# Will this change to a Trainium2 kernel pass its check?

The kernel runs 3 model parts in a row (f5, fnetb, gmlpl) on the 8 cores of one Trainium2 chip. It is written with Tile and Bass and kept as a source tree under src/, which a build step joins into one file. The check builds it, runs it in the instruction-level simulator with the race detector on, and compares the outputs with a reference. The source before the change passes.

## The change

~~~diff
--- a/src/f5/config.py
+++ b/src/f5/config.py
@@ -5,6 +5,6 @@
 EPS = 1e-6
 SCALE = 0.125
 PER_CORE = D // CORES
-WARM_FIRST, WARM_TURN, WARM_MIX, WARM_NORM, WARM_TOKENS = 16, 24, 8, 9, 10
-WARM_STEP = 5
+WARM_FIRST, WARM_TURN, WARM_MIX, WARM_NORM, WARM_TOKENS = 16, 24, 8, 8, 10
+WARM_STEP = 3
 
--- a/src/f5/front.py
+++ b/src/f5/front.py
@@ -27,9 +27,9 @@
     first.scale_by_act(2)
     first.scale(1)
     first.scale(3)
-    modulate.add_one(nc, s, early)
     first.finish(4)
     spread = rope.spread(nc, s, b)
+    modulate.add_one(nc, s, early)
     first.scale(5)
     first.scale(4)
     s.wait(nc.tensor, early.ready)
--- a/src/f5/rope.py
+++ b/src/f5/rope.py
@@ -13,7 +13,7 @@
     marks = []
     for t, two in enumerate((b.cos2, b.sin2)):
         src = b.cs[:, t, :, :].unsqueeze(3).unsqueeze(2).broadcast_to([128, KT, 2, 32, 2])
-        marks.append(s.up("pool", nc.gpsimd.tensor_copy(two[:, :, :].rearrange("p a (h i u) -> p a h i u", h=2, u=2), src)))
+        marks.append(s.up("act", nc.scalar.copy(two[:, :, :].rearrange("p a (h i u) -> p a h i u", h=2, u=2), src)))
     return marks
 def turn(nc, arena, s, b, consts, marks):
     for t, two in enumerate((b.cos2, b.sin2)):
@@ -22,8 +22,8 @@
             out = spare(arena, 2 + 3 * t + a // 2)[:, (a % 2) * 128 : (a % 2) * 128 + 128]
             last = nc.tensor.transpose(out, two[:, 2 * (2 - a // 2) + a % 2, :], consts.eye)
     s.up("pe", last)
-    s.keep(b.cs[:, :, :, :], by="pool")
-    s.keep(b.cos2[:, :, :], b.sin2[:, :, :], by="pe pool")
+    s.keep(b.cs[:, :, :, :], by="act")
+    s.keep(b.cos2[:, :, :], b.sin2[:, :, :], by="pe act")
 def take(nc, arena, s, b, bank, free=None):
     t, j = (bank - 2) // 3, (bank - 2) % 3
     dst = (b.cosT, b.sinT)[t][:, :].rearrange("p (c b i) -> p b c i", b=BLOCKS, i=BLOCK)[:, j]
--- a/src/fnetb/stages.py
+++ b/src/fnetb/stages.py
@@ -36,7 +36,7 @@
         if i == 0:
             stream.together(vectors.load(f, ins, 1))
             stream.hold()
-            stream.load(weights[0][6:] + up[:2] + down[:1])
+            stream.load(weights[0][6:] + up[:2])
             stream.hold(2)
             stream.load(up[2:])
             fed(k, i)
@@ -58,9 +58,9 @@
                 vectors.spread(nc, arena, s, f, consts)
             keep_warm(nc, arena, sections, consts, 6, WARM_SPREAD)
             stream.hold()
-            stream.load(down[1:2])
+            stream.load(down[:1])
             stream.hold(2)
-            stream.load(down[2:])
+            stream.load(down[1:])
             value_weights(stream, g, ins, me)
             small_loads(stream, g, own, ins, me)
             stream.hold(3)
~~~

## Review

The change moves the rotary spread copies from the pool engine to the act engine, moves modulate.add_one, lowers warm-up counts and reorders weight loads. Which files make up src/?

~~~text
$ wc -l src/*
    1 src/NAME
  206 src/build.py
   33 src/common/arena.py
   26 src/common/columns.py
   48 src/common/consts.py
   69 src/common/exchange.py
   25 src/common/norm.py
   28 src/common/pieces.py
   43 src/common/section.py
   37 src/common/stream.py
   21 src/common/warm.py
  129 src/f5/attention.py
    9 src/f5/config.py
   32 src/f5/ffn.py
   48 src/f5/front.py
   48 src/f5/ln1.py
   27 src/f5/loads.py
   51 src/f5/modulate.py
   32 src/f5/norm2.py
   31 src/f5/oproj.py
   38 src/f5/plan.py
   98 src/f5/project.py
   34 src/f5/rope.py
   55 src/f5/stages.py
   18 src/f5/tail.py
    7 src/fnetb/config.py
   29 src/fnetb/ffn.py
   22 src/fnetb/layer.py
   11 src/fnetb/loads.py
   28 src/fnetb/mix.py
   27 src/fnetb/norm1.py
   30 src/fnetb/norm2.py
   17 src/fnetb/partial.py
   27 src/fnetb/plan.py
   67 src/fnetb/stages.py
   15 src/fnetb/tables.py
   19 src/fnetb/vectors.py
    7 src/gmlpl/config.py
   51 src/gmlpl/gate.py
   19 src/gmlpl/loads.py
   19 src/gmlpl/norm.py
   17 src/gmlpl/plan.py
   52 src/gmlpl/project.py
   45 src/gmlpl/stages.py
   22 src/gmlpl/tables.py
   20 src/gmlpl/total.py
   16 src/main.py
    9 src/outputs.py
   39 src/schedule.py
 1802 total
~~~

The listing gives the files of src/, with front.py at 48 lines and rope.py at 34. What order do the instructions of src/f5/front.py take around modulate.add_one and rope.spread?

~~~text
$ cat -n src/f5/front.py | sed -n '1,48p'
1	from src.common.warm import warm
2	from src.f5 import modulate, rope
3	from src.f5.config import WARM_FIRST, WARM_TURN
4	from src.f5.ln1 import FirstNorm
5	SPARE = 384
6	def near(nc, arena, s, b, consts):
7	    consts.fill(nc, s)
8	    out = arena.bank(0, modulate.NEAR, at=SPARE)
9	    s.wait(nc.tensor, modulate.silu_cond(nc, s, b, consts, arena.bank16(1, 1, at=2 * SPARE)))
10	    mark = modulate.product(nc, s, b, b.w_near, modulate.NEAR, out)
11	    modulate.rows(nc, s, consts, b.near_part, arena.bank(1, 128, rows=modulate.NEAR, at=SPARE), b.near_rows, modulate.copy(nc, s, out, b.near_part, mark))
12	    s.keep(b.w_near[:, :], b.silu16[:, :], b.cond[:, :], by="pe act")
13	    s.keep(b.half[:, :], b.silu[:, :], b.near_rows[:, :], by="act")
14	    s.keep(b.near_part[:, :], *arena.banks(0), by="pe act")
15	def run(nc, arena, s, b, consts, early):
16	    turned = early.transpose(nc, s, arena.bank16(0, early.n, at=2 * SPARE + 32), consts)
17	    first = FirstNorm(nc, arena, s, b, consts)
18	    first.stats(0)
19	    first.stats_by_act(1)
20	    early.copy(nc, s, turned)
21	    first.stats(2)
22	    first.scale_by_act(0)
23	    first.stats(3)
24	    first.finish(1)
25	    first.stats_by_act(4)
26	    first.stats(5)
27	    first.scale_by_act(2)
28	    first.scale(1)
29	    first.scale(3)
30	    modulate.add_one(nc, s, early)
31	    first.finish(4)
32	    spread = rope.spread(nc, s, b)
33	    first.scale(5)
34	    first.scale(4)
35	    s.wait(nc.tensor, early.ready)
36	    warm(nc, arena, consts, 0, WARM_FIRST, cols=128, at=SPARE)
37	    for a, n in ((0, WARM_TURN), (1, 2), (3, 2), (5, 2), (2, 0)):
38	        first.turn(a)
39	        if n:
40	            warm(nc, arena, consts, 0, n, cols=128, at=SPARE)
41	    mod = modulate.total(nc, s, b, consts, arena.bank(1, modulate.NEAR, at=SPARE), b.near, 0, early.col("b_mod", 0, modulate.NEAR))
42	    last = first.turn(4, {1: mod})
43	    s.at(last, *arena.banks(0))
44	    rope.turn(nc, arena, s, b, consts, spread)
45	    first.keep()
46	    s.at(mod, b.mod[:, :])
47	    s.keep(b.near[:, :, :], consts.raw[:, :], consts.all[:, :], *arena.banks(*range(2, 8)), by="pe")
48	    s.keep(early.rows[:, :], early.cols[:, :], by="pe act dve pool")
~~~

Which waits and marks surround the two copies in rope.spread, and who reads cos2 and sin2 afterwards?

~~~text
$ cat -n src/f5/rope.py | sed -n '1,34p'
1	from concourse import mybir
2	from src.f5.config import BLOCK, BLOCKS, CORES, KT, T
3	ALU, ACTF = mybir.AluOpType, mybir.ActivationFunctionType
4	HALF = T // 2
5	BY_DVE = (2, 3)
6	def by_position(x):
7	    return x.rearrange("p (c b i) -> p c b i", b=BLOCKS, i=BLOCK)
8	def by_row(x):
9	    return x.rearrange("p (b c i) -> p c b i", b=BLOCKS, i=BLOCK)
10	def spare(arena, bank):
11	    return arena.bank16(bank, 256, at=768)
12	def spread(nc, s, b):
13	    marks = []
14	    for t, two in enumerate((b.cos2, b.sin2)):
15	        src = b.cs[:, t, :, :].unsqueeze(3).unsqueeze(2).broadcast_to([128, KT, 2, 32, 2])
16	        marks.append(s.up("pool", nc.gpsimd.tensor_copy(two[:, :, :].rearrange("p a (h i u) -> p a h i u", h=2, u=2), src)))
17	    return marks
18	def turn(nc, arena, s, b, consts, marks):
19	    for t, two in enumerate((b.cos2, b.sin2)):
20	        s.wait(nc.tensor, marks[t])
21	        for a in range(KT):
22	            out = spare(arena, 2 + 3 * t + a // 2)[:, (a % 2) * 128 : (a % 2) * 128 + 128]
23	            last = nc.tensor.transpose(out, two[:, 2 * (2 - a // 2) + a % 2, :], consts.eye)
24	    s.up("pe", last)
25	    s.keep(b.cs[:, :, :, :], by="pool")
26	    s.keep(b.cos2[:, :, :], b.sin2[:, :, :], by="pe pool")
27	def take(nc, arena, s, b, bank, free=None):
28	    t, j = (bank - 2) // 3, (bank - 2) % 3
29	    dst = (b.cosT, b.sinT)[t][:, :].rearrange("p (c b i) -> p b c i", b=BLOCKS, i=BLOCK)[:, j]
30	    src = spare(arena, bank).rearrange("p (c i) -> p c i", c=CORES)
31	    if bank in BY_DVE:
32	        return s.up("dve", nc.vector.tensor_copy(dst, src))
33	    s.wait(nc.scalar, free)
34	    return s.up("act", nc.scalar.copy(dst, src))
~~~

The listing gives src/common/section.py 43 lines, likely the home of up, wait and keep. How do s.up, s.wait and s.keep count and guard, and does each engine have its own semaphore?

~~~text
$ cat -n src/common/section.py | sed -n '1,43p'
1	from contextlib import contextmanager
2	LINES = ("pe", "act", "dve", "pool", "dma")
3	class Section:
4	    def __init__(self, sems):
5	        self.sems, self.count, self.done, self.kept = sems, dict.fromkeys(sems, 0), {}, []
6	    def up(self, line, ins, *final):
7	        step = 16 if line == "dma" else 1
8	        self.count[line] += step
9	        ins.then_inc(self.sems[line], step)
10	        mark = (self.sems[line], self.count[line])
11	        if final:
12	            self.done.setdefault(mark, []).extend(final)
13	        return mark
14	    def wait(self, engine, *marks):
15	        for mark in marks:
16	            if mark is not None:
17	                engine.wait_ge(*mark)
18	    def at(self, mark, *tensors):
19	        self.done.setdefault(mark, []).extend(tensors)
20	    def keep(self, *tensors, by):
21	        self.kept.append((tensors, by))
22	    def close(self):
23	        for line, n in self.count.items():
24	            if n:
25	                self.done.setdefault((self.sems[line], n), [])
26	        for tensors, by in self.kept:
27	            for line in by.split():
28	                if self.count[line]:
29	                    self.done[(self.sems[line], self.count[line])].extend(tensors)
30	class Sections:
31	    def __init__(self, tc):
32	        self.tc, self.turn = tc, dict.fromkeys(LINES, 0)
33	        self.sems = {line: [tc.alloc_semaphore(f"{line}_{i}") for i in range(2)] for line in LINES}
34	    @contextmanager
35	    def open(self, name, lines):
36	        sems = {}
37	        for line in lines.split():
38	            sems[line] = self.sems[line][self.turn[line] % 2]
39	            self.turn[line] += 1
40	        s = Section(sems)
41	        with self.tc.tile_critical(name=name, done=s.done):
42	            yield s
43	            s.close()
~~~

The listing gives src/common/stream.py 37 lines, likely the home of hold, load and together. How does the stream order weight loads, and what does a hold wait for?

~~~text
$ cat -n src/common/stream.py | sed -n '1,37p'
1	RING = 8
2	class Stream:
3	    def __init__(self, tc):
4	        self.tc, self.n = tc, 0
5	        self.ring = [tc.alloc_semaphore(f"load_{i}") for i in range(RING)]
6	        self.pace, self.steps = tc.alloc_semaphore("pace"), 0
7	        self.sent, self.sends = tc.alloc_semaphore("sent"), 0
8	    def load(self, loads, queue=None):
9	        queue = queue or self.tc.nc.sync
10	        for dst, src in loads:
11	            sem = self.ring[self.n % RING]
12	            with self.tc.tile_critical(name=f"load_{self.n}", done={(sem, 16): [dst.tensor.ap()]}):
13	                queue.dma_start(out=dst, in_=src).then_inc(sem, 16)
14	            self.n += 1
15	    def together(self, loads, queue=None):
16	        sem = self.ring[self.n % RING]
17	        whole = {dst.tensor.name: dst.tensor.ap() for dst, _ in loads}
18	        with self.tc.tile_critical(name=f"load_{self.n}", done={(sem, 16 * len(loads)): list(whole.values())}):
19	            for dst, src in loads:
20	                (queue or self.tc.nc.sync).dma_start(out=dst, in_=src).then_inc(sem, 16)
21	        self.n += 1
22	    def step(self, engine):
23	        engine.nop().then_inc(self.pace, 1)
24	        self.steps += 1
25	    def behind_sends(self, sections, consts):
26	        self.sends += 1
27	        with sections.open("sent", "pool") as s:
28	            s.up("pool", self.tc.nc.gpsimd.memset(consts.minus_half[:, :], -0.5))
29	            self.tc.nc.gpsimd.nop().then_inc(self.sent, 1)
30	            s.keep(consts.minus_half[:, :], by="pool")
31	        with self.tc.tile_critical(name=f"behind_{self.sends}", done={}):
32	            self.tc.nc.sync.wait_ge(self.sent, self.sends)
33	    def hold(self, ahead=1):
34	        with self.tc.tile_critical(name=f"hold_{self.steps + ahead}", done={}):
35	            self.tc.nc.sync.wait_ge(self.pace, self.steps + ahead)
36	def chunks(w):
37	    return w.rearrange("(k p) n -> p k n", p=128)
~~~

The listing gives src/fnetb/stages.py 67 lines. Where do the weight pieces named down load in the old order?

~~~text
$ cat -n src/fnetb/stages.py | sed -n '1,67p'
1	from src.common.exchange import open_to, share_tokens, stored_by_first, to_first, to_sibling
2	from src.common.warm import Pulse, keep_warm
3	from src.fnetb import layer as fnet
4	from src.fnetb import norm2, vectors
5	from src.fnetb.config import WARM_END, WARM_MIX, WARM_SHARE, WARM_SPREAD, WARM_STEP
6	from src.gmlpl.loads import other_weights, small_loads, value_weights
7	from src.outputs import y0_moves, y0_stores
8	def crossed(recv, part):
9	    return [(recv[0:64, :], part[64:, :]), (recv[64:, :], part[0:64, :])]
10	def fed(k, i):
11	    with k.sections.open(f"fed{i}", "pe act dve pool") as s:
12	        fnet.fed(k.nc, k.arena, s, k.f, k.cols, k.consts, i, k.stream)
13	    keep_warm(k.nc, k.arena, k.sections, k.consts, 2, WARM_END)
14	def run(k, me):
15	    nc, tc, arena, sections, stream, consts, ins, outs = k.nc, k.tc, k.arena, k.sections, k.stream, k.consts, k.ins, k.outs
16	    b, f, g, cols, own, weights = k.b, k.f, k.g, k.cols, k.own, k.weights
17	    for h in range(2):
18	        nc.vector.tensor_copy(f.xp[0:64, 384 * h : 384 * h + 384], b.y[h][0:64, :])
19	    up, down = weights[1][:3], weights[1][3:]
20	    stream.hold()
21	    stream.load(weights[0][5:6])
22	    for i in range(2):
23	        y0 = (b.y0[:, :, :],) if i == 0 else ()
24	        with open_to(tc, *(r[:, :] for r in f.mixr), *y0, sems=4 if i == 0 else 3, tied=False, stream="pair") as cc:
25	            for n, y in enumerate((*b.y, b.y_rest) if i == 0 else ()):
26	                nc.gpsimd.tensor_copy(b.y_all[:, 384 * n : 384 * n + y.shape[1]], y[:, :])
27	            with sections.open(f"mixed{i}", "pe act dve") as s:
28	                fnet.mixed(nc, arena, s, f, consts, i, stream)
29	            if i == 0:
30	                with sections.open("vectors0", "pe act") as s:
31	                    vectors.spread(nc, arena, s, f, consts)
32	            keep_warm(nc, arena, sections, consts, 4, WARM_MIX[i])
33	            to_sibling(tc, cc, [crossed(f.mixr[h], f.mixp[h]) for h in range(2)])
34	            if i == 0:
35	                to_first(tc, cc, y0_moves(b), 3, counted=False)
36	        if i == 0:
37	            stream.together(vectors.load(f, ins, 1))
38	            stream.hold()
39	            stream.load(weights[0][6:] + up[:2] + down[:1])
40	            stream.hold(2)
41	            stream.load(up[2:])
42	            fed(k, i)
43	        with open_to(tc, *(r[:, :] for r in f.recv), sems=3, tied=False, stream="pair") as cc:
44	            if i == 1:
45	                fed(k, i)
46	            to_sibling(tc, cc, [crossed(f.recv[h], f.part[h]) for h in range(2)])
47	        if i == 0:
48	            with open_to(tc, f.x1[:, :, :], sems=2) as cc:
49	                with sections.open("between", "pe dve pool") as s:
50	                    pulse = Pulse(nc, arena, s, consts, 0, WARM_STEP)
51	                    pulse.end(norm2.second_norm(nc, s, f, consts, 0, [x[:, :] for x in f.nx16], stream, pulse), WARM_SHARE)
52	                share_tokens(tc, cc, f.x1, [x[0:64, :] for x in f.nx16])
53	                stream.behind_sends(sections, consts)
54	                stored_by_first(tc, y0_stores(outs[0], b))
55	                with sections.open("residual", "pool") as s:
56	                    norm2.residual(nc, s, f)
57	            with sections.open("vectors1", "pe act") as s:
58	                vectors.spread(nc, arena, s, f, consts)
59	            keep_warm(nc, arena, sections, consts, 6, WARM_SPREAD)
60	            stream.hold()
61	            stream.load(down[1:2])
62	            stream.hold(2)
63	            stream.load(down[2:])
64	            value_weights(stream, g, ins, me)
65	            small_loads(stream, g, own, ins, me)
66	            stream.hold(3)
67	            other_weights(stream, g, ins, me)
~~~

The listing gives src/f5/modulate.py 51 lines. On which engine does add_one run, what does it wait for and what does it mark as ready?

~~~text
$ cat -n src/f5/modulate.py | sed -n '1,51p'
1	from concourse import mybir
2	from src.f5.config import KD
3	ALU, ACTF = mybir.AluOpType, mybir.ActivationFunctionType
4	NEAR, FAR = 2 * KD, 4 * KD
5	ROWS = 16
6	def silu_cond(nc, s, b, consts, out):
7	    s.wait(nc.tensor, consts.filled)
8	    s.wait(nc.scalar, s.up("pe", nc.tensor.transpose(out, b.cond[:, :], consts.ones[0:1, 0:1])))
9	    s.up("act", nc.scalar.activation(b.silu[:, :], out, ACTF.Tanh, scale=0.5))
10	    s.wait(nc.scalar, s.up("act", nc.scalar.activation(b.half[:, :], out, ACTF.Identity, scale=0.5)))
11	    return s.up("act", nc.scalar.activation(b.silu16[:, :], b.silu[:, :], ACTF.Identity, bias=b.half[:, :], scale=b.half[:, :]))
12	def product(nc, s, b, w, n, out):
13	    for j in range(n):
14	        last = nc.tensor.matmul(out[:, j : j + 1], w[:, j * 128 : (j + 1) * 128], b.silu16[:, :], start=True, stop=True)
15	    return s.up("pe", last)
16	def copy(nc, s, out, part, mark):
17	    s.wait(nc.scalar, mark)
18	    return s.up("act", nc.scalar.copy(part[:, :], out))
19	def rows(nc, s, consts, part, turned, dst, copied):
20	    s.wait(nc.tensor, copied)
21	    s.wait(nc.scalar, s.up("pe", nc.tensor.transpose(turned, part[:, :], consts.eye32)))
22	    return s.up("act", nc.scalar.copy(dst[:, :], turned))
23	def add_one(nc, s, early):
24	    s.wait(nc.gpsimd, early.ready)
25	    for m in (1, 4):
26	        col = early.col("b_mod", 8 * m, KD)
27	        last = nc.gpsimd.tensor_scalar_add(col, col, 1.0)
28	    s.up("pool", last)
29	def total(nc, s, b, consts, out, every, first, bias):
30	    n = every.shape[1]
31	    for u in range(n):
32	        last = nc.tensor.matmul(out[:, ROWS * u : ROWS * (u + 1)], every[:, u, :], consts.stack32, start=True, stop=True)
33	    s.wait(nc.vector, s.up("pe", last))
34	    return s.up("dve", nc.vector.tensor_tensor(b.mod[:, first : first + ROWS * n], out, bias, ALU.add))
35	def turn(nc, s, b, consts, out, mark):
36	    s.wait(nc.tensor, mark)
37	    s.wait(nc.scalar, s.up("pe", nc.tensor.transpose(out, b.mod[:, :], consts.eye32)))
38	    s.keep(b.mod[:, :], consts.raw[:, :], by="pe dve")
39	    return s.up("act", nc.scalar.copy(b.modT[:, :], out), b.modT[:, :])
40	def gates(nc, arena, s, b, consts):
41	    for i, m in enumerate((2, 5)):
42	        for h in range(2):
43	            out = arena.bank(2 * i + h, 512, rows=b.gates.shape[0])
44	            for c in range(4):
45	                one = consts.eye32[0:48, 8 * m + 4 * h + c : 8 * m + 4 * h + c + 1].broadcast_to([48, b.gates.shape[0]])
46	                last = nc.tensor.matmul(out[:, c * 128 : (c + 1) * 128], one, b.modT[:, :], start=True, stop=True)
47	            engine, line, move = ((nc.scalar, "act", nc.scalar.copy), (nc.vector, "dve", nc.vector.tensor_copy))[h]
48	            s.wait(engine, s.up("pe", last))
49	            s.up(line, move(b.gates[:, i, h * 512 : (h + 1) * 512], out))
50	    s.keep(b.modT[:, :], consts.raw[:, :], by="pe")
51	    s.keep(b.gates[:, :, :], *arena.banks(*range(4)), by="pe act dve")
~~~

src/f5/modulate.py shows add_one changing the b_mod columns on gpsimd after early.ready, and total reading them on vector with a wait on pe alone. Open hazards: that read, marks of act in rope, and the hold around down. On which engines do scale, finish and turn of src/f5/ln1.py run?

~~~text
$ cat -n src/f5/ln1.py | sed -n '1,48p'
1	from src.common.norm import ACTF, ALU, Norm
2	from src.f5.config import D, EPS, KD, KT
3	class FirstNorm:
4	    def __init__(self, nc, arena, s, b, consts):
5	        self.nc, self.arena, self.s, self.b, self.consts = nc, arena, s, b, consts
6	        self.known, self.ready, self.shift, self.squares = [None] * KT, [None] * KT, [None] * KT, None
7	    def stats(self, a):
8	        nc, s, b = self.nc, self.s, self.b
9	        norm = Norm(nc, s, EPS, b.stats6[:, a, :, :], b.mv6[:, a, :], b.rstd6[:, a, :], self.consts.minus_half[:, :])
10	        for j in range(2):
11	            norm.part(j, b.x[a][:, j * 512 : (j + 1) * 512])
12	        norm.finish()
13	        self.known[a], self.shift[a] = norm.ready, (b.mv6[:, a, 0:1], ALU.subtract)
14	    def stats_by_act(self, a):
15	        nc, s, b = self.nc, self.s, self.b
16	        total, minus = b.mv6[:, a, 0:1], b.nbias6[:, a, :]
17	        s.wait(nc.scalar, self.squares)
18	        s.wait(nc.scalar, s.up("act", nc.scalar.activation(b.junk[:, :], b.x[a], ACTF.Identity, accum_out=total)))
19	        s.wait(nc.scalar, s.up("act", nc.scalar.activation(minus, total, ACTF.Identity, scale=-1.0 / D)))
20	        self.squares = s.up("act", nc.scalar.activation(b.junk[:, :], b.x[a], ACTF.Square, bias=minus, accum_out=b.mv6[:, a, 1:2]))
21	        self.shift[a] = (minus, ALU.add)
22	    def finish(self, a):
23	        nc, s, b = self.nc, self.s, self.b
24	        var = b.mv6[:, a, 1:2]
25	        s.wait(nc.vector, self.squares)
26	        s.wait(nc.gpsimd, s.up("dve", nc.vector.tensor_scalar(var, var, 1.0 / D, EPS, ALU.mult, ALU.add)))
27	        self.known[a] = s.up("pool", nc.gpsimd.tensor_tensor(b.rstd6[:, a, :], var, self.consts.minus_half[:, :], ALU.pow))
28	    def scale(self, a):
29	        nc, s, b, (shift, op) = self.nc, self.s, self.b, self.shift[a]
30	        s.wait(nc.vector, self.known[a])
31	        self.ready[a] = s.up("dve", nc.vector.tensor_scalar(b.x[a], b.x[a], shift, b.rstd6[:, a, :], op, ALU.mult))
32	    def scale_by_act(self, a):
33	        nc, s, b = self.nc, self.s, self.b
34	        bias = b.nbias6[:, a, :]
35	        s.wait(nc.vector, self.known[a])
36	        s.wait(nc.scalar, s.up("dve", nc.vector.tensor_scalar(bias, self.shift[a][0], -1.0, b.rstd6[:, a, :], ALU.mult, ALU.mult)))
37	        self.ready[a] = s.up("act", nc.scalar.activation(b.x[a], b.x[a], ACTF.Identity, bias=bias, scale=b.rstd6[:, a, :]))
38	    def turn(self, a, busy={}):
39	        nc, s, b = self.nc, self.s, self.b
40	        s.wait(nc.tensor, self.ready[a])
41	        for k in sorted(range(KD), key=lambda k: k in busy):
42	            s.wait(nc.tensor, busy.get(k))
43	            out = self.arena.bank16(k, 128, at=a * 128)
44	            last = nc.tensor.transpose(out, b.x[a][:, k * 128 : (k + 1) * 128], self.consts.eye)
45	        return s.up("pe", last)
46	    def keep(self):
47	        b = self.b
48	        self.s.keep(*b.x.all(), b.junk[:, :], b.stats6[:, :, :, :], b.mv6[:, :, :], b.rstd6[:, :, :], b.nbias6[:, :, :], self.consts.minus_half[:, :], by="pe act dve pool")
~~~

src/f5/front.py keeps early.rows and early.cols by pe, act, dve and pool. In src/common/columns.py, what is early.ready and which engines write the columns?

~~~text
$ cat -n src/common/columns.py | sed -n '1,26p'
1	from src.common.arena import BF16, F32
2	class Columns:
3	    def __init__(self, arena, region, name, parts):
4	        self.first, n = {}, 0
5	        for part, rows in parts:
6	            self.first[part], n = n, n + rows
7	        self.n = n
8	        self.rows = arena.place(name + "_rows", region.take([128, 128], BF16), [n, 128], BF16)
9	        self.cols = arena.place(name + "_cols", region.take([128, n], F32), [128, n], F32)
10	    def load(self, name, vector):
11	        first, n = self.first[name], vector.shape[0] // 128
12	        return (self.rows[first : first + n, :], vector.rearrange("(k p) -> k p", p=128))
13	    def transpose(self, nc, s, out, consts):
14	        self.out = out
15	        return s.up("pe", nc.tensor.transpose(out, self.rows[:, :], consts.eye[0 : self.n, 0 : self.n]))
16	    def copy(self, nc, s, turned):
17	        s.wait(nc.scalar, turned)
18	        self.ready = s.up("act", nc.scalar.copy(self.cols[:, :], self.out))
19	    def turn(self, nc, s, out, consts):
20	        turned = self.transpose(nc, s, out, consts)
21	        self.copy(nc, s, turned)
22	        s.at(turned, self.rows[:, :])
23	        s.at(self.ready, self.cols[:, :])
24	    def col(self, name, k=0, n=1):
25	        at = self.first[name] + k
26	        return self.cols[:, at : at + n]
~~~

src/f5/front.py places add_one after finish(4) now, and src/f5/ln1.py takes known[4] at the pool instruction of finish(4), so the b_mod read may lose its wait. src/f5/ln1.py takes norm.ready from Norm.finish for known[5]. In src/common/norm.py, on which engines do part and finish run, and which mark is ready?

~~~text
$ cat -n src/common/norm.py | sed -n '1,25p'
1	from concourse import mybir
2	ALU, ACTF = mybir.AluOpType, mybir.ActivationFunctionType
3	class Norm:
4	    def __init__(self, nc, s, eps, parts, mv, rstd, minus_half):
5	        self.nc, self.s, self.eps = nc, s, eps
6	        self.parts, self.mv, self.rstd, self.minus_half = parts, mv, rstd, minus_half
7	    def part(self, j, x):
8	        self.last = self.s.up("dve", self.nc.vector.bn_stats(out=self.parts[:, j, :], in_=x))
9	    def finish(self):
10	        nc, s, mv = self.nc, self.s, self.mv
11	        s.wait(nc.vector, self.last)
12	        s.wait(nc.vector, s.up("dve", nc.vector.bn_aggr(out=mv[:, 0:2], in_=self.parts)))
13	        s.wait(nc.gpsimd, s.up("dve", nc.vector.tensor_scalar_add(mv[:, 1:2], mv[:, 1:2], self.eps)))
14	        self.ready = s.up("pool", nc.gpsimd.tensor_tensor(self.rstd, mv[:, 1:2], self.minus_half, ALU.pow))
15	    def by_dve(self, out, x, mark=True):
16	        self.s.wait(self.nc.vector, self.ready)
17	        ins = self.nc.vector.tensor_scalar(out, x, self.mv[:, 0:1], self.rstd, ALU.subtract, ALU.mult)
18	        self.done = self.s.up("dve", ins)
19	        return self.done
20	    def bias(self, out):
21	        self.s.wait(self.nc.vector, self.ready)
22	        self.biased = self.s.up("dve", self.nc.vector.tensor_scalar(out, self.mv[:, 0:1], -1.0, self.rstd, ALU.mult, ALU.mult))
23	    def by_act(self, out, x, bias):
24	        self.s.wait(self.nc.scalar, self.biased)
25	        return self.s.up("act", self.nc.scalar.activation(out, x, ACTF.Identity, bias=bias, scale=self.rstd))
~~~

src/common/stream.py shows hold waiting for the count steps plus ahead of pace, and step raising it. In src/fnetb/layer.py, where does the step stand beside the reads of the weights named down?

~~~text
$ cat -n src/fnetb/layer.py | sed -n '1,22p'
1	from src.common.norm import Norm
2	from src.common.warm import Pulse, warm
3	from src.fnetb import ffn, mix, norm1, partial
4	from src.fnetb.config import EPS, WARM_NORM, WARM_STEP
5	def mixed(nc, arena, s, f, consts, i, stream):
6	    x, x_own = f.x[i], (f.xp, f.x2)[i]
7	    mix.over_features(nc, arena, s, f, x_own, mix.over_tokens(nc, arena, s, f, x, stream))
8	    s.keep(x_own[:, :], f.z[:, :], by="dve")
9	    s.keep(x[:, :, :], f.ct[:, :, :, :], f.uT[:, :, :], f.cosd[:, :, :], f.sind[:, :, :], *arena.banks(0, 2, 6), by="pe act dve")
10	def fed(nc, arena, s, f, cols, consts, i, stream):
11	    norm = Norm(nc, s, EPS, f.stats[:, :, :], f.mv[:, :], f.rstd[:, :], consts.minus_half[:, :])
12	    pulse = Pulse(nc, arena, s, consts, 2, WARM_STEP)
13	    for h in range(2):
14	        partial.arrive(nc, s, f, h, f.mixr, norm, pulse)
15	    stream.step(nc.vector)
16	    warm(nc, arena, consts, 2, WARM_NORM)
17	    marks, res = norm1.first_norm(nc, arena, s, f, cols, consts, i, norm)
18	    hidden = ffn.up(nc, arena, s, f, cols, i, marks)
19	    ffn.down(nc, arena, s, f, i, hidden, res)
20	    s.keep(f.xT[:, :, :], *f.up[i].all(), *f.down[i].all(), f.hT[:, :, :], cols.cols[:, :], consts.all[:, :], *arena.banks(*range(8)), by="pe act dve")
21	    s.keep(f.z[:, :], f.zn[:, :], f.res[:, :], f.stats[:, :, :], f.mv[:, :], f.rstd[:, :], f.nbias[:, :], f.ga[:, :], f.bab[:, :],
22	           f.mixr[0][:, :], f.mixr[1][:, :], consts.minus_half[:, :], by="act dve pool")
~~~

src/fnetb/layer.py puts its step before ffn.up and ffn.down. In src/fnetb/mix.py, is the step taken once for each mixed section and ahead of any read of down?

~~~text
$ cat -n src/fnetb/mix.py | sed -n '1,28p'
1	from src.fnetb import partial
2	from src.fnetb.config import HALF_D, KH, MINE, SLOTS
3	def over_tokens(nc, arena, s, f, x, stream):
4	    marks = []
5	    for k in range(KH):
6	        out = arena.bank(k, 2 * MINE)
7	        for j in range(SLOTS):
8	            last = nc.tensor.matmul(out, x[:, j, k * 128 : (k + 1) * 128], f.ct[:, j, :, :], start=j == 0, stop=j == SLOTS - 1)
9	        done = s.up("pe", last)
10	        if k == 0:
11	            stream.step(nc.tensor)
12	        if k % 2:
13	            s.wait(nc.vector, done)
14	            marks.append(s.up("dve", nc.vector.tensor_copy(f.uT[:, k, :], out)))
15	        else:
16	            s.wait(nc.scalar, done)
17	            marks.append(s.up("act", nc.scalar.copy(f.uT[:, k, :], out)))
18	    return marks
19	def over_features(nc, arena, s, f, x_own, marks):
20	    for h in range(2):
21	        at = slice(h * HALF_D, (h + 1) * HALF_D)
22	        out = arena.bank(6 + h, HALF_D)
23	        for k in range(KH):
24	            if h == 0:
25	                s.wait(nc.tensor, marks[k])
26	            for part, table in enumerate((f.cosd, f.sind)):
27	                last = nc.tensor.matmul(out, f.uT[:, k, part * MINE : (part + 1) * MINE], table[:, k, at], start=k + part == 0, stop=k == KH - 1 and part == 1)
28	        partial.leave(nc, s, f, h, out, s.up("pe", last), f.mixp, x_own)
~~~

src/fnetb/mix.py and layer.py put both pace steps before the reads of down. The order of total's read after add_one must come from a semaphore. Does the check report the vector read of b_mod beside the gpsimd add?

## Verdict

1. The change moves add_one behind finish(4) and rope.spread, moves spread from pool to act, loads down[:1] later, and lowers warm-up counts.
2. Before, add_one stood ahead of finish(4) on gpsimd (front.py 30-31). scale(4) waits on vector for known[4], the pool mark of finish(4) (ln1.py 27, 30), so vector passed add_one before total read b_mod columns 0 to 15 (front.py 41, modulate.py 34).
3. Now known[4] precedes add_one. known[5] comes from stats(5), earlier still (norm.py 14). total waits on vector for pe alone; pe has waited for early.ready and for ready marks of dve and act. No wait read between add_one and total carries its pool mark, and columns 8 to 15 are written by its m=1 pass.
4. This race weighs most and should fire, even if the values likely come out right.
5. Rope: pe waits for the act marks (rope.py 20), and both keep calls name act.
6. Loads: the hold before down[:1] needs the step in mix.py 11; the next needs layer.py 15. Both precede the reads of down in ffn.down (layer.py 19), so no cycle is seen.

Forecast: data race.

## The check

~~~text
tile_stack_f5_fnetb_gmlpl.py: 47 modules, 1644 lines
E   concourse.bass_interp.WorkerRaceCondition: Worker process crashed during simulation: 1 (exit code 1), 3 (exit code 1), 6 (exit code 1), 7 (exit code 1)
E   Worker 1 raised bass_rust.RaceCondition: Single-core race (core 0)
E   READ(timed_kernel/early_cols_102) without proper synchronization with prior op WRITE(timed_kernel/early_cols_102) which is Pool instruction #15, but this READ is only synchronized with Pool instructions through #14.
E   Prior Instruction I-481 :  PL TensorScalarPtr wait:S[act_1]>=4 out=[dt.float32@timed_kernel/early_cols_102_set+8:[[51, 128], [1, 8]]] in=[dt.float32@timed_kernel/early_cols_102_set+8:[[51, 128], [1, 8]], 1] op0=AluOpType.add reverse0=False op1=AluOpType.bypass reverse1=False apply_transpose=False is_tensor_scalar_addr=False is_scalar_tensor_tensor=False is_tensor_tensor_scan=False negate_second_output=False  layer=timed_kernel
E   Current Instruction I-581 : DVE TensorTensor wait:S[pe_0]>=3 out=[dt.float32@timed_kernel/f5_mod_173_set:[[48, 128], [1, 16]]] in=[dt.float32@banks0_set+896:[[1024, 128], [1, 16]], dt.float32@timed_kernel/early_cols_102_set:[[51, 128], [1, 16]]] op=AluOpType.add  update:S[dve_1]++1 layer=timed_kernel
E   Prior WRITE AP: PhysicalAccessPattern(ap=[[51, 128], [1, 8]], offset=8, dtype=dt.float32, dynamic_ap_info=None, memref='timed_kernel/early_cols_102', memsetref='timed_kernel/early_cols_102_set', shape_register=None, bass_ap=None)
E   Current READ AP: PhysicalAccessPattern(ap=[[51, 128], [1, 16]], offset=0, dtype=dt.float32, dynamic_ap_info=None, memref='timed_kernel/early_cols_102', memsetref='timed_kernel/early_cols_102_set', shape_register=None, bass_ap=None)
E   Shadow view of prior WRITE:158
E   Shadow view of current READ:243
E   Prior Instruction Traceback:
E     File "test_sim_stack_f5_fnetb_gmlpl.py", line 1161, in test_tile_stack_f5_fnetb_gmlpl
E       _rtest()
E     File "test_sim_stack_f5_fnetb_gmlpl.py", line 867, in test_tile_stack_f5_fnetb_gmlpl
E       _ret = tile_stack_f5_fnetb_gmlpl_kernel(tc, ins, outs)
E     File "src/main.py:16, in tile_stack_f5_fnetb_gmlpl_kernel
E       schedule__run(tc, ins, outs)
E     File "src/schedule.py:37, in schedule__run
E       me = f5_stages__run(k)
E     File "src/f5/stages.py:17, in f5_stages__run
E       f5_front__run(nc, arena, s, b, consts, early)
E     File "src/f5/front.py:32, in f5_front__run
E       f5_modulate__add_one(nc, s, early)
E     File "src/f5/modulate.py:27, in f5_modulate__add_one
E       last = nc.gpsimd.tensor_scalar_add(col, col, 1.0)
E   Current Instruction Traceback:
E     File "test_sim_stack_f5_fnetb_gmlpl.py", line 1161, in test_tile_stack_f5_fnetb_gmlpl
E       _rtest()
E     File "test_sim_stack_f5_fnetb_gmlpl.py", line 867, in test_tile_stack_f5_fnetb_gmlpl
E       _ret = tile_stack_f5_fnetb_gmlpl_kernel(tc, ins, outs)
E     File "src/main.py:16, in tile_stack_f5_fnetb_gmlpl_kernel
E       schedule__run(tc, ins, outs)
E     File "src/schedule.py:37, in schedule__run
E       me = f5_stages__run(k)
E     File "src/f5/stages.py:17, in f5_stages__run
E       f5_front__run(nc, arena, s, b, consts, early)
E     File "src/f5/front.py:41, in f5_front__run
E       mod = f5_modulate__total(nc, s, b, consts, arena.bank(1, f5_modulate__NEAR, at=f5_front__SPARE), b.near, 0, early.col("b_mod", 0, f5_modulate__NEAR))
E     File "src/f5/modulate.py:34, in f5_modulate__total
E       return s.up("dve", nc.vector.tensor_tensor(b.mod[:, first : first + f5_modulate__ROWS * n], out, bias, f5_modulate__ALU.add))
E   caused by RuntimeError: in instruction I-581: OpDebugInfo(OpDebugInfoData { op_name: None, tensorizer_id: None, filename: Some("tile_stack_f5_fnetb_gmlpl.py"), lineno: Some(489), bass_funcname: Some("f5_modulate__total"), kernel_name: Some("test_tile_stack_f5_fnetb_gmlpl:timed_kernel"), 
E   (The other workers' errors are in this exception's `raised`, and on stderr.)
1 failed
~~~

## Finding the cause

The check reported a race on early_cols_102: the read by I-581 on DVE is synchronized with Pool through #14, while the write by I-481 is Pool #15. The patch hands the pool mark of add_one to vector ahead of total. Does the run pass with that wait and with add_one kept behind finish(4)?

The message names a DVE read of early_cols_102 at front.py line 41 and modulate.py line 34, columns 0 to 15, against the Pool add at modulate.py line 27, columns 8 to 15. The read is synchronized with Pool through #14, and the add is #15. The change moved add_one in front.py from before finish(4) to after rope.spread. Before, the pool mark of finish(4), known[4], came after the add, and scale(4) made vector wait for it ahead of total. Now known[4] comes before the add, and total itself makes vector wait for pe alone, whose waits read in front.py and ln1.py bring no later pool mark. The mark that add_one makes at modulate.py line 28 was thrown away; the patch returns it and lets vector wait for it.

~~~diff
--- a/src/f5/front.py
+++ b/src/f5/front.py
@@ -29,7 +29,7 @@
     first.scale(3)
     first.finish(4)
     spread = rope.spread(nc, s, b)
-    modulate.add_one(nc, s, early)
+    added = modulate.add_one(nc, s, early)
     first.scale(5)
     first.scale(4)
     s.wait(nc.tensor, early.ready)
@@ -38,6 +38,7 @@
         first.turn(a)
         if n:
             warm(nc, arena, consts, 0, n, cols=128, at=SPARE)
+    s.wait(nc.vector, added)
     mod = modulate.total(nc, s, b, consts, arena.bank(1, modulate.NEAR, at=SPARE), b.near, 0, early.col("b_mod", 0, modulate.NEAR))
     last = first.turn(4, {1: mod})
     s.at(last, *arena.banks(0))
--- a/src/f5/modulate.py
+++ b/src/f5/modulate.py
@@ -25,7 +25,7 @@
     for m in (1, 4):
         col = early.col("b_mod", 8 * m, KD)
         last = nc.gpsimd.tensor_scalar_add(col, col, 1.0)
-    s.up("pool", last)
+    return s.up("pool", last)
 def total(nc, s, b, consts, out, every, first, bias):
     n = every.shape[1]
     for u in range(n):
~~~

The check likely passes: vector now waits for the pool count of add_one before it reads the b_mod columns, and add_one's own wait for early.ready and the Pool waits ahead of it need only work written ahead of that new wait, so no new cycle is expected. The scalar copies of rope.spread were built without a refusal.

~~~text
tile_stack_f5_fnetb_gmlpl.py: 47 modules, 1645 lines
Relative error of output 0 in the simulator: 2.421e-03
Relative error of output 1 in the simulator: 4.587e-03
Relative error of output 2 in the simulator: 6.136e-03
1 passed
~~~

The fix was run again with one part left out at a time (lines of the changed kernel):
- src/f5/front.py:32: needed; without it: E   NameError: name 'added' is not defined
- src/f5/front.py:41: needed; without it: E   concourse.bass_interp.WorkerRaceCondition: Worker process crashed during simulation: 1 (exit code 1), 2 (exit code 1), 3 (exit code 1), 4 (exit code 1), 5 (exit code 1)
- src/f5/modulate.py:28: needed; without it: E   concourse.bass_interp.WorkerRaceCondition: Worker process crashed during simulation: 1 (exit code 1), 2 (exit code 1), 3 (exit code 1), 7 (exit code 1)

## Why

In src/f5/front.py the change moved add_one behind finish(4). Its Pool write to columns 8 to 15 of early_cols had been covered by the vector wait in scale(4) on known[4], the pool mark of finish(4); afterwards that mark came before the write. The check raised RaceCondition: total's DVE read was synchronized with Pool through #14, while the write was #15. With add_one left in its new place, returning its mark and making vector wait for it before total passed; without that wait the run ended in WorkerRaceCondition again.

In this kernel, total's read of early_cols held when vector had first waited for a pool mark made at or after add_one's last add, whether known[4] or add_one's own, and failed when the pool marks it had waited for all came before the adds.

Read before the verdict: src/f5/front.py:1-48, src/f5/rope.py:1-34, src/common/section.py:1-43, src/common/stream.py:1-37, src/fnetb/stages.py:1-67, src/f5/modulate.py:1-51, src/f5/ln1.py:1-48, src/common/columns.py:1-26, src/common/norm.py:1-25, src/fnetb/layer.py:1-22, src/fnetb/mix.py:1-28.
